# Will this change to a Trainium2 kernel pass its check?

The kernel runs 3 model parts in a row (lintf, moonenc, read2) on the 8 cores of one Trainium2 chip. It is written with Tile and Bass and kept as a source tree under src/, which a build step joins into one file. The check builds it, runs it in the instruction-level simulator with the race detector on, and compares the outputs with a reference. The source before the change passes.

## The change

~~~diff
--- a/src/moonenc/config.py
+++ b/src/moonenc/config.py
@@ -8,5 +8,5 @@
 ROW = 64
 PE_A, AC_A, DV_A, PO_A = 5, 5, 12, 1
 PE_B, AC_B, DV_B = 4, 1, 5
-PE_C, AC_C, DV_C, PO_C = 8, 5, 9, 1
+PE_C, AC_C, DV_C, PO_C = 9, 6, 9, 1
 
--- a/src/moonenc/mlp.py
+++ b/src/moonenc/mlp.py
@@ -12,39 +12,46 @@
     pe0, dv0 = l * C.PE_C, l * C.DV_C
     pe.wait_ge(T.land_mix[l], 16)
     x = M.mixA[:].rearrange("p s e -> p (s e)").rearrange("p (c b) -> p b c", b=4)
-    out = banks.half(K.pairs, 0)
-    mm.turn(pe, K.c.ident, [(out[: C.KP, b * C.OWN : (b + 1) * C.OWN], x[:, b, :]) for b in range(4)]).then_inc(T.peC, 1)
-    dve.wait_ge(T.peC, pe0 + 1)
-    dve.tensor_copy(M.mT[:].rearrange("p b t -> p (b t)"), out[: C.KP, : 4 * C.OWN]).then_inc(T.dvC, 1)
+    for n in range(2):
+        out = banks.half(K.pairs, 6 * n)
+        mm.turn(pe, K.c.ident, [(out[: C.KP, b * C.OWN : (b + 1) * C.OWN], x[:, 2 * n + b, :]) for b in range(2)]).then_inc(T.peC, 1)
+    for n, engine in enumerate((dve, K.act)):
+        src, dst = banks.half(K.pairs, 6 * n)[: C.KP, : 2 * C.OWN], M.mT[:, 2 * n : 2 * n + 2, :].rearrange("p b t -> p (b t)")
+        engine.wait_ge(T.peC, pe0 + n + 1)
+        if n == 0:
+            dve.tensor_copy(dst, src).then_inc(T.dvC, 1)
+        else:
+            K.act.activation(dst, src, AF.Copy).then_inc(T.acC, 1)
     wait_load(K, f"wo{l}")
-    warm.spin(pe, K.c.ident, banks.bank(K.pairs, 6), 2)
+    warm.spin(pe, K.c.ident, banks.bank(K.pairs, 1), 1)
     pe.wait_ge(T.dvC, dv0 + 1)
+    pe.wait_ge(T.acC, l * C.AC_C + 1)
     acc = banks.bank(K.pairs, 1)[: C.OWN, : C.D]
     mm.chain(pe, acc, [(M.mT[:, b, :], M.w["o"][:, b, :]) for b in range(C.KB)]).then_inc(T.peC, 1)
-    dve.wait_ge(T.peC, pe0 + 2)
+    dve.wait_ge(T.peC, pe0 + 3)
     dve.tensor_tensor(M.x[:], acc, M.x0 if l == 0 else M.x[:], OP.add).then_inc(T.dvC, 1)
     dve.wait_ge(T.dvC, dv0 + 2)
     meanwhile()
     normed.rows(K, M.x[:], T.dvC, T.poC, l * C.PO_C, dv0 + 2)
-    normed.turned(K, M.hM, C.GAIN + 2 * l + 1, 1, T.peC, T.acC, T.dvC, pe0 + 2, l * C.AC_C, dv0 + 2)
+    normed.turned(K, M.hM, C.GAIN + 2 * l + 1, 1, T.peC, T.acC, T.dvC, pe0 + 3, l * C.AC_C + 1, dv0 + 2)
 def hidden(K, l):
     pe, act, M, T = K.pe, K.act, K.m, K.mm
     wait_load(K, f"up{l}")
     wait_load(K, f"b_up{l}")
     warm.spin(pe, K.c.ident, banks.bank(K.pairs, 6), 2)
-    pe.wait_ge(T.dvC, l * C.DV_C + 8)
-    pe.wait_ge(T.acC, l * C.AC_C + 2)
     m = 0
     for g, count in enumerate(C.UP):
         acc = banks.bank(K.pairs, 4 + g)
         for n in range(count):
-            pairs = []
-            for b in range(C.KB):
+            for b in normed.ORDER:
+                if m + n == 0:
+                    normed.wait_block(K, b, T.acC, T.dvC, l * C.AC_C + 1, l * C.DV_C + 2)
                 k = C.KP + (b == C.KB - 1)
-                pairs.append((M.up[:k, b, :].rearrange("p (c m) -> p m c", m=C.HB)[:, m + n, :], M.hM[:k, b, :]))
-            last = mm.chain(pe, acc[:, n * C.OWN : (n + 1) * C.OWN], pairs)
+                w = M.up[:k, b, :].rearrange("p (c m) -> p m c", m=C.HB)[:, m + n, :]
+                out = acc[:, n * C.OWN : (n + 1) * C.OWN]
+                last = pe.matmul(out, w, M.hM[:k, b, :], start=b == 0, stop=b == 3, skip_group_check=True)
         last.then_inc(T.peC, 1)
-        act.wait_ge(T.peC, l * C.PE_C + 5 + g)
+        act.wait_ge(T.peC, l * C.PE_C + 6 + g)
         dst = M.hid[:, m : m + count, :].rearrange("p m t -> p (m t)")
         act.activation(dst, acc[:, : count * C.OWN], AF.Gelu_apprx_tanh).then_inc(T.acC, 1)
         m += count
@@ -58,10 +65,10 @@
     wait_load(K, f"dn{l}")
     m = 0
     for g, count in enumerate(C.UP):
-        pe.wait_ge(T.acC, l * C.AC_C + 3 + g)
+        pe.wait_ge(T.acC, l * C.AC_C + 4 + g)
         last = mm.chain(pe, acc, [(M.hid[:, m + n, :], M.dn[:, m + n, :]) for n in range(count)], start=False, stop=g == 2)
         m += count
     last.then_inc(T.peC, 1)
-    dve.wait_ge(T.peC, l * C.PE_C + 8)
+    dve.wait_ge(T.peC, l * C.PE_C + 9)
     dve.tensor_tensor(M.x[:] if l == 0 else M.y[:], acc, M.x[:], OP.add).then_inc(T.dvC, 1)
 
--- a/src/moonenc/normed.py
+++ b/src/moonenc/normed.py
@@ -33,4 +33,7 @@
                 K.dve.tensor_scalar(dst, src, g, None, OP.mult).then_inc(mark, 1)
             else:
                 K.act.activation(dst, src, AF.Copy, scale=g).then_inc(mark, 1)
+ORDER = (0, 2, 1, 3)
+def wait_block(K, b, ac, dv, ac0, dv0):
+    K.pe.wait_ge(dv if b < 2 else ac, dv0 + 5 + b if b < 2 else ac0 + b - 1)
 
--- a/src/moonenc/project.py
+++ b/src/moonenc/project.py
@@ -1,7 +1,8 @@
-from src.common import banks, exchange, mm
+from src.common import banks, exchange
 from src.common.names import AF, OP
 from src.common.stream import RING
 from src.moonenc import config as C
+from src.moonenc import normed
 from src.order import N
 def tables(K):
     pool, c, M = K.pool, K.c, K.mm
@@ -11,12 +12,15 @@
     pool.tensor_copy(c.turn[:, 1], c.turn_raw[:]).then_inc(M.vec, 1)
 def sums(K, l):
     pe, M, T = K.pe, K.m, K.mm
-    pe.wait_ge(T.dvA, l * C.DV_A + 6)
-    pe.wait_ge(T.acA, l * C.AC_A + 2)
     for n, name in enumerate("qkv"):
         load = N[f"m.w{name}{l}"]
         pe.wait_ge(K.ring[load % RING], 16 * (load // RING + 1))
-        mm.chain(pe, banks.bank(K.pairs, 2 + n)[: C.OWN, : C.D], [(M.hT[:, b, :], M.w[name][:, b, :]) for b in range(C.KB)]).then_inc(T.peA, 1)
+        out = banks.bank(K.pairs, 2 + n)[: C.OWN, : C.D]
+        for b in normed.ORDER:
+            if n == 0:
+                normed.wait_block(K, b, T.acA, T.dvA, l * C.AC_A, l * C.DV_A)
+            last = pe.matmul(out, M.hT[:, b, :], M.w[name][:, b, :], start=b == 0, stop=b == 3)
+        last.then_inc(T.peA, 1)
 def turn_by_position(K, l):
     act, dve, pool, M, T = K.act, K.dve, K.pool, K.m, K.mm
     pe0, ac0, dv0 = l * C.PE_A, l * C.AC_A, l * C.DV_A
--- a/src/order.py
+++ b/src/order.py
@@ -10,7 +10,7 @@
     ("lm", "land_h3", 16), ("lm", "out_h", 64), "r.tab0", "m.wq0", "m.wk0", "m.wv0",
     ("lm", "land_p3", 16), ("lm", "out_p", 64), "m.wo0", "r.tab1",
     ("mm", "land_qkv0", 16), ("mm", "out_qkv0", 16), "m.dn0", "m.wq1", "m.wk1", "m.wv1",
-    ("mm", "land_mix0", 16), ("mm", "out_mix0", 16), "r.tab2", ("mm", "peC", 2), "m.wo1", ("mm", "peC", 7), "m.up1", "m.b_up1",
+    ("mm", "land_mix0", 16), ("mm", "out_mix0", 16), "r.tab2", ("mm", "peC", 3), "m.wo1", ("mm", "peC", 8), "m.up1", "m.b_up1",
     ("mm", "land_qkv1", 16), ("mm", "out_qkv1", 16), "m.dn1", "r.tab3",
     ("mm", "land_mix1", 16), ("mm", "out_mix1", 16), "r.tab4", "r.tab5", "r.gate", "r.up", "r.wd", "r.g_m", "r.g_out",
 )
~~~

## Review

The diff moves transposes, copies and semaphore counts in src/moonenc/mlp.py and splits the PSUM output over banks.half(K.pairs, 0) and banks.half(K.pairs, 6). Which waits and increments surround these hunks in the unchanged file, and which banks does it use?

~~~text
$ cat -n src/moonenc/mlp.py | sed -n '1,70p'
1	from src.common import banks, mm, warm
2	from src.common.names import AF, OP, P
3	from src.common.stream import RING
4	from src.moonenc import config as C
5	from src.moonenc import normed
6	from src.order import N
7	def wait_load(K, name):
8	    n = N["m." + name]
9	    K.pe.wait_ge(K.ring[n % RING], 16 * (n // RING + 1))
10	def merge(K, l, meanwhile):
11	    pe, dve, M, T = K.pe, K.dve, K.m, K.mm
12	    pe0, dv0 = l * C.PE_C, l * C.DV_C
13	    pe.wait_ge(T.land_mix[l], 16)
14	    x = M.mixA[:].rearrange("p s e -> p (s e)").rearrange("p (c b) -> p b c", b=4)
15	    out = banks.half(K.pairs, 0)
16	    mm.turn(pe, K.c.ident, [(out[: C.KP, b * C.OWN : (b + 1) * C.OWN], x[:, b, :]) for b in range(4)]).then_inc(T.peC, 1)
17	    dve.wait_ge(T.peC, pe0 + 1)
18	    dve.tensor_copy(M.mT[:].rearrange("p b t -> p (b t)"), out[: C.KP, : 4 * C.OWN]).then_inc(T.dvC, 1)
19	    wait_load(K, f"wo{l}")
20	    warm.spin(pe, K.c.ident, banks.bank(K.pairs, 6), 2)
21	    pe.wait_ge(T.dvC, dv0 + 1)
22	    acc = banks.bank(K.pairs, 1)[: C.OWN, : C.D]
23	    mm.chain(pe, acc, [(M.mT[:, b, :], M.w["o"][:, b, :]) for b in range(C.KB)]).then_inc(T.peC, 1)
24	    dve.wait_ge(T.peC, pe0 + 2)
25	    dve.tensor_tensor(M.x[:], acc, M.x0 if l == 0 else M.x[:], OP.add).then_inc(T.dvC, 1)
26	    dve.wait_ge(T.dvC, dv0 + 2)
27	    meanwhile()
28	    normed.rows(K, M.x[:], T.dvC, T.poC, l * C.PO_C, dv0 + 2)
29	    normed.turned(K, M.hM, C.GAIN + 2 * l + 1, 1, T.peC, T.acC, T.dvC, pe0 + 2, l * C.AC_C, dv0 + 2)
30	def hidden(K, l):
31	    pe, act, M, T = K.pe, K.act, K.m, K.mm
32	    wait_load(K, f"up{l}")
33	    wait_load(K, f"b_up{l}")
34	    warm.spin(pe, K.c.ident, banks.bank(K.pairs, 6), 2)
35	    pe.wait_ge(T.dvC, l * C.DV_C + 8)
36	    pe.wait_ge(T.acC, l * C.AC_C + 2)
37	    m = 0
38	    for g, count in enumerate(C.UP):
39	        acc = banks.bank(K.pairs, 4 + g)
40	        for n in range(count):
41	            pairs = []
42	            for b in range(C.KB):
43	                k = C.KP + (b == C.KB - 1)
44	                pairs.append((M.up[:k, b, :].rearrange("p (c m) -> p m c", m=C.HB)[:, m + n, :], M.hM[:k, b, :]))
45	            last = mm.chain(pe, acc[:, n * C.OWN : (n + 1) * C.OWN], pairs)
46	        last.then_inc(T.peC, 1)
47	        act.wait_ge(T.peC, l * C.PE_C + 5 + g)
48	        dst = M.hid[:, m : m + count, :].rearrange("p m t -> p (m t)")
49	        act.activation(dst, acc[:, : count * C.OWN], AF.Gelu_apprx_tanh).then_inc(T.acC, 1)
50	        m += count
51	    act.preload_act_table(AF.Exp)
52	def second(K, l):
53	    pe, dve, M, T = K.pe, K.dve, K.m, K.mm
54	    acc = banks.bank(K.pairs, 0)[: C.OWN, : C.D]
55	    row = slice(C.ROW, C.ROW + 1)
56	    wait_load(K, "b_dn")
57	    mm.chain(pe, acc, [(K.c.ones[row, : C.OWN], K.c.rows[row, l * C.D : (l + 1) * C.D])], stop=False)
58	    wait_load(K, f"dn{l}")
59	    m = 0
60	    for g, count in enumerate(C.UP):
61	        pe.wait_ge(T.acC, l * C.AC_C + 3 + g)
62	        last = mm.chain(pe, acc, [(M.hid[:, m + n, :], M.dn[:, m + n, :]) for n in range(count)], start=False, stop=g == 2)
63	        m += count
64	    last.then_inc(T.peC, 1)
65	    dve.wait_ge(T.peC, l * C.PE_C + 8)
66	    dve.tensor_tensor(M.x[:] if l == 0 else M.y[:], acc, M.x[:], OP.add).then_inc(T.dvC, 1)
~~~

The diff adds ORDER and wait_block to src/moonenc/normed.py, with thresholds dv0 + 5 + b and ac0 + b - 1. Which engine writes each block in turned, in what order, and with what increments?

~~~text
$ cat -n src/moonenc/normed.py | sed -n '1,40p'
1	from src.common import banks, mm, norm
2	from src.common.names import AF, OP
3	from src.moonenc import config as C
4	def rows(K, x, dv, po, po0, dv0, meanwhile=None):
5	    dve, pool, M = K.dve, K.pool, K.m
6	    var = M.mv[:, 1:2]
7	    norm.moments(dve, M.st, x, C.D).then_inc(dv, 1)
8	    dve.wait_ge(dv, dv0 + 1)
9	    dve.bn_aggr(M.mv[:], M.st[:]).then_inc(dv, 1)
10	    dve.wait_ge(dv, dv0 + 2)
11	    dve.tensor_scalar(var, var, C.EPS, None, OP.add).then_inc(dv, 1)
12	    pool.wait_ge(dv, dv0 + 3)
13	    norm.inverse(pool, M.rstd[:], var, K.c.half[: C.OWN]).then_inc(po, 1)
14	    if meanwhile:
15	        meanwhile()
16	    dve.wait_ge(po, po0 + 1)
17	    norm.center(dve, M.xh[:], x, M.mv[:, 0:1], M.rstd[:]).then_inc(dv, 1)
18	def turned(K, out, gain, pair, pe, ac, dv, pe0, ac0, dv0):
19	    x = K.m.xh[:].rearrange("p (c b) -> p b c", b=4)
20	    K.pe.wait_ge(dv, dv0 + 4)
21	    for n in range(2):
22	        bank = banks.half(K.pairs, 2 * pair + n)
23	        pairs = [(bank[: C.KP, b * C.OWN : (b + 1) * C.OWN], x[:, 2 * n + b, :]) for b in range(2)]
24	        mm.turn(K.pe, K.c.ident, pairs).then_inc(pe, 1)
25	    for n, engine, mark in ((0, K.dve, dv), (1, K.act, ac)):
26	        bank = banks.half(K.pairs, 2 * pair + n)
27	        engine.wait_ge(pe, pe0 + n + 1)
28	        for b in range(2):
29	            src, dst = bank[: C.KP, b * C.OWN : (b + 1) * C.OWN], out[: C.KP, 2 * n + b, :]
30	            at = gain + 4 * (2 * n + b)
31	            g = K.c.cols[: C.KP, at : at + 1]
32	            if n == 0:
33	                K.dve.tensor_scalar(dst, src, g, None, OP.mult).then_inc(mark, 1)
34	            else:
35	                K.act.activation(dst, src, AF.Copy, scale=g).then_inc(mark, 1)
~~~

The diff calls banks.half and banks.bank with numbers 0, 1 and 6 in src/moonenc/mlp.py. Where in src/ are these defined, and who else takes a bank or half of the PSUM pairs?

~~~text
$ grep -rnE 'banks\.|def (bank|half|pair)|pairs' src
src/schedule.py:23:    K.pairs, K.ring, K.c = banks.place(nc), stream.ring(tc), Consts(nc)
src/schedule.py:51:    both = [K.c.ident, K.r.h2A, K.r.tab, K.r.tabT, K.r.tab4, *K.pairs]
src/schedule.py:52:    return [t[:] for t in found + K.pairs], [t[:] for t in own + both if t is not K.r.finA]
src/common/mm.py:1:def chain(pe, out, pairs, start=True, stop=True):
src/common/mm.py:2:    pairs = list(pairs)
src/common/mm.py:3:    for n, (lhsT, rhs) in enumerate(pairs):
src/common/mm.py:4:        last = pe.matmul(out, lhsT, rhs, start=start and n == 0, stop=stop and n == len(pairs) - 1, skip_group_check=True)
src/common/mm.py:6:def turn(pe, ident, pairs):
src/common/mm.py:7:    for out, src in pairs:
src/common/banks.py:4:def bank(pairs, k):
src/common/banks.py:5:    return pairs[k // 2][:, k % 2, :]
src/common/banks.py:6:def half(pairs, k):
src/common/banks.py:7:    return pairs[k // 2][:, k % 2, :].bitcast(BF)
src/moonenc/mlp.py:15:    out = banks.half(K.pairs, 0)
src/moonenc/mlp.py:20:    warm.spin(pe, K.c.ident, banks.bank(K.pairs, 6), 2)
src/moonenc/mlp.py:22:    acc = banks.bank(K.pairs, 1)[: C.OWN, : C.D]
src/moonenc/mlp.py:34:    warm.spin(pe, K.c.ident, banks.bank(K.pairs, 6), 2)
src/moonenc/mlp.py:39:        acc = banks.bank(K.pairs, 4 + g)
src/moonenc/mlp.py:41:            pairs = []
src/moonenc/mlp.py:44:                pairs.append((M.up[:k, b, :].rearrange("p (c m) -> p m c", m=C.HB)[:, m + n, :], M.hM[:k, b, :]))
src/moonenc/mlp.py:45:            last = mm.chain(pe, acc[:, n * C.OWN : (n + 1) * C.OWN], pairs)
src/moonenc/mlp.py:54:    acc = banks.bank(K.pairs, 0)[: C.OWN, : C.D]
src/moonenc/project.py:19:        mm.chain(pe, banks.bank(K.pairs, 2 + n)[: C.OWN, : C.D], [(M.hT[:, b, :], M.w[name][:, b, :]) for b in range(C.KB)]).then_inc(T.peA, 1)
src/moonenc/project.py:23:    qk = K.pairs[1][: C.OWN, :, : C.D].rearrange("p t (h e) -> p t h e", e=C.E)
src/moonenc/project.py:27:    v = banks.bank(K.pairs, 4)[: C.OWN, : C.D].rearrange("p (h e) -> p h e", e=C.E)
src/moonenc/normed.py:22:        bank = banks.half(K.pairs, 2 * pair + n)
src/moonenc/normed.py:23:        pairs = [(bank[: C.KP, b * C.OWN : (b + 1) * C.OWN], x[:, 2 * n + b, :]) for b in range(2)]
src/moonenc/normed.py:24:        mm.turn(K.pe, K.c.ident, pairs).then_inc(pe, 1)
src/moonenc/normed.py:26:        bank = banks.half(K.pairs, 2 * pair + n)
src/moonenc/attend.py:8:    k0, k1, q0, q1 = (banks.half(K.pairs, n)[:52] for n in (4, 5, 7, 6))
src/moonenc/attend.py:10:        pairs = [(out[:, n * P : (n + 1) * P], x[:, i, cols]) for n, i in enumerate(tiles)]
src/moonenc/attend.py:11:        mm.turn(pe, K.c.ident, pairs).then_inc(T.peB, 1)
src/moonenc/attend.py:28:        out = K.pairs[i % 2][:, n, :384]
src/moonenc/attend.py:33:    softmax.minus_max(K.dve, K.m.nm[:, i : i + 1], K.pairs[i % 2][:, :, :384]).then_inc(K.mm.mx, 1)
src/moonenc/attend.py:40:    softmax.exps(act, pr, K.pairs[i % 2][:, :, :384], M.nm[:, i : i + 1], M.rs[:, i : i + 1]).then_inc(T.ex, 1)
src/moonenc/attend.py:48:    out = banks.half(K.pairs, 4 + i % 2)
src/moonenc/attend.py:52:    T, src, dst = K.mm, banks.half(K.pairs, 4 + i % 2)[:, :768], K.m.pT[:, i % 2].rearrange("p t q -> p (t q)")
src/moonenc/attend.py:66:    out = banks.bank(K.pairs, 6)[:, i * 52 : (i + 1) * 52]
src/moonenc/attend.py:74:    out = banks.bank(K.pairs, 6)[:, :312].rearrange("p (i e) -> p i e", e=52)
src/moonenc/attend.py:80:        warm.spin(K.pe, K.c.ident, banks.bank(K.pairs, 7), count)
(98 lines in all)
~~~

The lines of src/moonenc/normed.py show blocks 0 and 1 marked by dve and blocks 2 and 3 by act, matching wait_block; the PSUM list was cut at 40 of 98 lines. The diff shifts peC and acC counts: which lines in src/ increment or wait on peC, acC, PE_C or AC_C, so which absolute counts may have been left unshifted?

~~~text
$ grep -rnE 'peC|acC|dvC|PE_C|AC_C|DV_C' src
src/order.py:13:    ("mm", "land_mix0", 16), ("mm", "out_mix0", 16), "r.tab2", ("mm", "peC", 2), "m.wo1", ("mm", "peC", 7), "m.up1", "m.b_up1",
src/moonenc/config.py:11:PE_C, AC_C, DV_C, PO_C = 8, 5, 9, 1
src/moonenc/mlp.py:12:    pe0, dv0 = l * C.PE_C, l * C.DV_C
src/moonenc/mlp.py:16:    mm.turn(pe, K.c.ident, [(out[: C.KP, b * C.OWN : (b + 1) * C.OWN], x[:, b, :]) for b in range(4)]).then_inc(T.peC, 1)
src/moonenc/mlp.py:17:    dve.wait_ge(T.peC, pe0 + 1)
src/moonenc/mlp.py:18:    dve.tensor_copy(M.mT[:].rearrange("p b t -> p (b t)"), out[: C.KP, : 4 * C.OWN]).then_inc(T.dvC, 1)
src/moonenc/mlp.py:21:    pe.wait_ge(T.dvC, dv0 + 1)
src/moonenc/mlp.py:23:    mm.chain(pe, acc, [(M.mT[:, b, :], M.w["o"][:, b, :]) for b in range(C.KB)]).then_inc(T.peC, 1)
src/moonenc/mlp.py:24:    dve.wait_ge(T.peC, pe0 + 2)
src/moonenc/mlp.py:25:    dve.tensor_tensor(M.x[:], acc, M.x0 if l == 0 else M.x[:], OP.add).then_inc(T.dvC, 1)
src/moonenc/mlp.py:26:    dve.wait_ge(T.dvC, dv0 + 2)
src/moonenc/mlp.py:28:    normed.rows(K, M.x[:], T.dvC, T.poC, l * C.PO_C, dv0 + 2)
src/moonenc/mlp.py:29:    normed.turned(K, M.hM, C.GAIN + 2 * l + 1, 1, T.peC, T.acC, T.dvC, pe0 + 2, l * C.AC_C, dv0 + 2)
src/moonenc/mlp.py:35:    pe.wait_ge(T.dvC, l * C.DV_C + 8)
src/moonenc/mlp.py:36:    pe.wait_ge(T.acC, l * C.AC_C + 2)
src/moonenc/mlp.py:46:        last.then_inc(T.peC, 1)
src/moonenc/mlp.py:47:        act.wait_ge(T.peC, l * C.PE_C + 5 + g)
src/moonenc/mlp.py:49:        act.activation(dst, acc[:, : count * C.OWN], AF.Gelu_apprx_tanh).then_inc(T.acC, 1)
src/moonenc/mlp.py:61:        pe.wait_ge(T.acC, l * C.AC_C + 3 + g)
src/moonenc/mlp.py:64:    last.then_inc(T.peC, 1)
src/moonenc/mlp.py:65:    dve.wait_ge(T.peC, l * C.PE_C + 8)
src/moonenc/mlp.py:66:    dve.tensor_tensor(M.x[:] if l == 0 else M.y[:], acc, M.x[:], OP.add).then_inc(T.dvC, 1)
src/moonenc/plan.py:35:NAMES = ("peA", "acA", "dvA", "poA", "peB", "acB", "dvB", "sc", "mx", "ex", "tn", "evd", "eva", "va", "peC", "acC", "dvC", "poC", "vec")
src/moonenc/program.py:24:        K.dve.wait_ge(K.lm.y if l == 0 else T.dvC, 1 if l == 0 else C.DV_C)
src/read2/plan.py:51:NAMES = ("pe", "ac", "dv", "po", "fp", "fd", "fa", "sc", "mx", "ex", "tn", "ev", "va", "acc", "peC", "acC", "dvC", "sent")
src/read2/program.py:11:    K.dve.wait_ge(K.mm.dvC, 18)
src/read2/combine.py:9:    dve.tensor_reduce(least, minus, AX.X, OP.min).then_inc(T.dvC, 1)
src/read2/combine.py:10:    act.wait_ge(T.dvC, 1)
src/read2/combine.py:11:    act.activation(R.cf[:], minus, AF.Exp, scale=-1.0, bias=least).then_inc(T.acC, 1)
src/read2/combine.py:12:    dve.wait_ge(T.acC, 1)
src/read2/combine.py:13:    dve.scalar_tensor_tensor(R.cs[:], R.cf[:], 1.0, sums, OP.mult, OP.mult, accum_out=total).then_inc(T.dvC, 1)
src/read2/combine.py:14:    dve.wait_ge(T.dvC, 2)
src/read2/combine.py:15:    dve.reciprocal(total, total).then_inc(T.dvC, 1)
src/read2/combine.py:16:    dve.wait_ge(T.dvC, 3)
src/read2/combine.py:17:    dve.tensor_scalar(R.cs[:], R.cf[:], total, None, OP.mult).then_inc(T.dvC, 1)
src/read2/combine.py:18:    dve.wait_ge(T.dvC, 4)
src/read2/combine.py:21:    dve.tensor_tensor(R.wide[:], R.cs[:].unsqueeze(2).to_broadcast(shape), one.unsqueeze(1).to_broadcast(shape), OP.mult).then_inc(T.dvC, 1)
src/read2/combine.py:22:    pe.wait_ge(T.dvC, 5)
src/read2/combine.py:24:    mm.chain(pe, out, [(R.wide[:].rearrange("p s r -> p (s r)"), one)]).then_inc(T.peC, 1)
src/read2/combine.py:25:    dve.wait_ge(T.peC, 1)
(49 lines in all)
~~~

The earlier PSUM list in src/ stopped inside src/moonenc/attend.py. Hazard one is a shared bank 0, 1 or 6 while merge runs with its meanwhile hook. Which users of K.pairs outside src/moonenc exist, and who calls merge, hidden, second and sums?

~~~text
$ grep -rnE 'banks\.(half|bank)\(.*(, [016]\)|2 \*|n\)|i\)|6)|K\.pairs\[|merge\(|hidden\(|second\(|sums\(' src
src/moonenc/mlp.py:10:def merge(K, l, meanwhile):
src/moonenc/mlp.py:15:    out = banks.half(K.pairs, 0)
src/moonenc/mlp.py:20:    warm.spin(pe, K.c.ident, banks.bank(K.pairs, 6), 2)
src/moonenc/mlp.py:22:    acc = banks.bank(K.pairs, 1)[: C.OWN, : C.D]
src/moonenc/mlp.py:30:def hidden(K, l):
src/moonenc/mlp.py:34:    warm.spin(pe, K.c.ident, banks.bank(K.pairs, 6), 2)
src/moonenc/mlp.py:52:def second(K, l):
src/moonenc/mlp.py:54:    acc = banks.bank(K.pairs, 0)[: C.OWN, : C.D]
src/moonenc/project.py:12:def sums(K, l):
src/moonenc/project.py:19:        mm.chain(pe, banks.bank(K.pairs, 2 + n)[: C.OWN, : C.D], [(M.hT[:, b, :], M.w[name][:, b, :]) for b in range(C.KB)]).then_inc(T.peA, 1)
src/moonenc/project.py:23:    qk = K.pairs[1][: C.OWN, :, : C.D].rearrange("p t (h e) -> p t h e", e=C.E)
src/moonenc/normed.py:22:        bank = banks.half(K.pairs, 2 * pair + n)
src/moonenc/normed.py:26:        bank = banks.half(K.pairs, 2 * pair + n)
src/moonenc/attend.py:8:    k0, k1, q0, q1 = (banks.half(K.pairs, n)[:52] for n in (4, 5, 7, 6))
src/moonenc/attend.py:28:        out = K.pairs[i % 2][:, n, :384]
src/moonenc/attend.py:33:    softmax.minus_max(K.dve, K.m.nm[:, i : i + 1], K.pairs[i % 2][:, :, :384]).then_inc(K.mm.mx, 1)
src/moonenc/attend.py:40:    softmax.exps(act, pr, K.pairs[i % 2][:, :, :384], M.nm[:, i : i + 1], M.rs[:, i : i + 1]).then_inc(T.ex, 1)
src/moonenc/attend.py:52:    T, src, dst = K.mm, banks.half(K.pairs, 4 + i % 2)[:, :768], K.m.pT[:, i % 2].rearrange("p t q -> p (t q)")
src/moonenc/attend.py:66:    out = banks.bank(K.pairs, 6)[:, i * 52 : (i + 1) * 52]
src/moonenc/attend.py:74:    out = banks.bank(K.pairs, 6)[:, :312].rearrange("p (i e) -> p i e", e=52)
src/moonenc/program.py:34:        project.sums(K, l)
src/moonenc/program.py:49:            mlp.merge(K, l, lambda: (late.window(K, LC.LATE_WINDOWS[3]), spin(0, 6)))
src/moonenc/program.py:55:            mlp.merge(K, l, lambda: (fill.window(K, WINDOWS[3]), spin(0, 5), K.pe.wait_ge(K.lm.y, 3)))
src/moonenc/program.py:57:        mlp.hidden(K, l)
src/moonenc/program.py:58:        mlp.second(K, l)
src/read2/readout.py:7:    a, b = (banks.half(K.pairs, n) for n in (2, 3))
src/read2/readout.py:23:    out = [K.pairs[g % 2][:, n, :] for n in range(2)]
src/read2/readout.py:34:    softmax.minus_max(dve, out[:, g : g + 1], K.pairs[g % 2][:]).then_inc(T.mx, 1)
src/read2/readout.py:44:    softmax.exps(act, pr, K.pairs[g % 2][:], R.nm[:, g : g + 1], R.gs[:, g : g + 1]).then_inc(T.ex, 1)
src/read2/readout.py:63:    out, total, final = K.pairs[3][:, :, : C.HALF], R.stat[:, 1:2], g == C.GROUPS - 1
src/read2/mlp.py:33:def hidden(K):
src/read2/mlp.py:37:    turned = [banks.half(K.pairs, n)[: C.KP, :384] for n in range(2)]
src/read2/mlp.py:58:    out = banks.half(K.pairs, 3)[: C.KP, :256]
src/read2/mlp.py:68:        acc = banks.bank(K.pairs, 4 + n)[:, : C.HALF]
src/read2/mlp.py:80:    R, z = K.r, K.pairs[0][: C.OWN, :, : C.HALF]
src/read2/mlp.py:87:    z = K.pairs[0][: C.OWN, :, : C.HALF]
src/read2/program.py:15:    mlp.hidden(K)
src/read2/combine.py:33:        acc = banks.bank(K.pairs, n)[: C.OWN, : C.HALF]
src/lintf/norm1.py:50:            out = banks.half(K.pairs, b)[:, :768].rearrange("p (j i c) -> p j i c", j=2, i=3)
src/lintf/mix.py:24:        src = banks.bank(K.pairs, n)[:, : tiles * P].rearrange("p (i t) -> p i t", t=P)
(57 lines in all)
~~~

The cut list showed attend.py lines 66 and 74 using bank 6 and line 33 using pairs 0 and 1. Hazard two is the new transpose into bank 6 over an unread mix sum. Which engine reads bank 6, and what orders that read before the land_mix wait at mlp.py line 13?

~~~text
$ cat -n src/moonenc/attend.py | sed -n '1,80p'
1	from src.common import banks, exchange, mm, softmax, warm
2	from src.common.names import AF, OP, P
3	from src.moonenc import config as C
4	def heads(K, l):
5	    pe, act, dve, M, T = K.pe, K.act, K.dve, K.m, K.mm
6	    x, pe0 = M.qkvA, l * C.PE_B
7	    pe.wait_ge(T.land_qkv[l], 16)
8	    k0, k1, q0, q1 = (banks.half(K.pairs, n)[:52] for n in (4, 5, 7, 6))
9	    for out, tiles, cols in ((k0, range(3), slice(52, 104)), (k1, range(3, 6), slice(52, 104)), (q0, range(1), slice(0, 52)), (q1, range(1, 6), slice(0, 52))):
10	        pairs = [(out[:, n * P : (n + 1) * P], x[:, i, cols]) for n, i in enumerate(tiles)]
11	        mm.turn(pe, K.c.ident, pairs).then_inc(T.peB, 1)
12	    act.wait_ge(T.peB, pe0 + 2)
13	    act.activation(M.kT[:52, 384:], k1[:, :384], AF.Copy).then_inc(T.acB, 1)
14	    for n, (dst, src) in enumerate(((M.kT[:52, :384], k0[:, :384]), (M.qT[:52, :P], q0[:, :P]), (M.qT[:52, P:], q1[:, : 5 * P]))):
15	        dve.wait_ge(T.peB, pe0 + (1, 3, 4)[n])
16	        dve.tensor_copy(dst, src).then_inc(T.dvB, 1)
17	def moved(l, i):
18	    on_act = sum(t <= i for t in C.ON_ACT)
19	    return l * len(C.ON_ACT) + on_act, l * (6 - len(C.ON_ACT)) + i + 1 - on_act
20	def scores(K, l, i):
21	    pe, M, T = K.pe, K.m, K.mm
22	    if i < 2:
23	        pe.wait_ge(T.dvB, l * C.DV_B + 2 + i)
24	        pe.wait_ge(T.acB, l * C.AC_B + 1)
25	    if i >= 2:
26	        pe.wait_ge(T.ex, 6 * l + i - 1)
27	    for n in range(2):
28	        out = K.pairs[i % 2][:, n, :384]
29	        last = pe.matmul(out, M.qT[:, i * P : (i + 1) * P], M.kT[:, n * 384 : (n + 1) * 384], start=True, stop=True)
30	    last.then_inc(T.sc, 1)
31	def row_max(K, l, i):
32	    K.dve.wait_ge(K.mm.sc, 6 * l + i + 1)
33	    softmax.minus_max(K.dve, K.m.nm[:, i : i + 1], K.pairs[i % 2][:, :, :384]).then_inc(K.mm.mx, 1)
34	def weights(K, l, i):
35	    act, M, T = K.act, K.m, K.mm
36	    act.wait_ge(T.mx, 6 * l + i + 1)
37	    if i >= 2:
38	        act.wait_ge(T.tn, 6 * l + i - 1)
39	    pr = M.pr[:, i % 2, :].rearrange("p (n k) -> p n k", n=2)
40	    softmax.exps(act, pr, K.pairs[i % 2][:, :, :384], M.nm[:, i : i + 1], M.rs[:, i : i + 1]).then_inc(T.ex, 1)
41	def turned(K, l, i):
42	    pe, T = K.pe, K.mm
43	    pe.wait_ge(T.ex, 6 * l + i + 1)
44	    if i >= 2:
45	        a, d = moved(l, i - 2)
46	        pe.wait_ge(T.eva, a)
47	        pe.wait_ge(T.evd, d)
48	    out = banks.half(K.pairs, 4 + i % 2)
49	    pr = K.m.pr[:, i % 2, :]
50	    mm.turn(pe, K.c.ident, [(out[:, t * P : (t + 1) * P], pr[:, t * P : (t + 1) * P]) for t in range(6)]).then_inc(T.tn, 1)
51	def out_of_psum(K, l, i):
52	    T, src, dst = K.mm, banks.half(K.pairs, 4 + i % 2)[:, :768], K.m.pT[:, i % 2].rearrange("p t q -> p (t q)")
53	    engine = K.act if i in C.ON_ACT else K.dve
54	    engine.wait_ge(T.tn, 6 * l + i + 1)
55	    if i >= 2:
56	        engine.wait_ge(T.va, 6 * l + i - 1)
57	    if i in C.ON_ACT:
58	        K.act.activation(dst, src, AF.Copy).then_inc(T.eva, 1)
59	    else:
60	        K.dve.tensor_copy(dst, src).then_inc(T.evd, 1)
61	def values(K, l, i):
62	    pe, M, T = K.pe, K.m, K.mm
63	    a, d = moved(l, i)
64	    pe.wait_ge(T.eva, a)
65	    pe.wait_ge(T.evd, d)
66	    out = banks.bank(K.pairs, 6)[:, i * 52 : (i + 1) * 52]
67	    mm.chain(pe, out, [(M.pT[:, i % 2, t, :], M.qkvA[:, t, 104:156]) for t in range(6)]).then_inc(T.va, 1)
68	def divided(K, l):
69	    dve, pool, M, T = K.dve, K.pool, K.m, K.mm
70	    dve.wait_ge(T.ex, 6 * l + 6)
71	    dve.reciprocal(M.rs[:], M.rs[:]).then_inc(T.dvB, 1)
72	    dve.wait_ge(T.va, 6 * l + 6)
73	    dve.wait_ge(T.dvB, l * C.DV_B + 4)
74	    out = banks.bank(K.pairs, 6)[:, :312].rearrange("p (i e) -> p i e", e=52)
75	    dve.tensor_tensor(M.mix[:], out, M.rs[:].unsqueeze(2).to_broadcast([P, 6, 52]), OP.mult).then_inc(T.dvB, 1)
76	    pool.wait_ge(T.dvB, l * C.DV_B + 5)
77	    exchange.scatter(pool, M.mixA[:], M.mix[:], T.land_mix[l], getattr(T, f"out_mix{l}"), "R (S r) i e -> S (i r) R e", r=16)
78	def run(K, l):
79	    def spin(count):
80	        warm.spin(K.pe, K.c.ident, banks.bank(K.pairs, 7), count)
~~~

The lines show attend.py reading bank 6 on dve at lines 74-75, before the scatter at line 77; the grep before them showed a merge call at program.py 49 with late.window. Outside C's own counts, order.py line 13 is the other absolute peC wait. What does program.py run around sums, merge and hidden, with which pair for turned?

~~~text
$ cat -n src/moonenc/program.py | sed -n '1,62p'
1	from src.common import banks, warm
2	from src.lintf import config as LC
3	from src.lintf import late
4	from src.moonenc import attend, mlp, normed, project
5	from src.moonenc import config as C
6	from src.read2 import fill
7	from src.read2.config import WINDOWS
8	def prepare(K):
9	    K.pool.memset(K.m.hM[96:, 3, :], 1.0).then_inc(K.mm.vec, 1)
10	    for n, t in enumerate((K.m.qT, K.m.kT)):
11	        K.pool.wait_ge(K.mm.vec, 3 + n)
12	        K.pool.memset(t[:], 0.0).then_inc(K.mm.vec, 1)
13	def run(K):
14	    M, T = K.m, K.mm
15	    def spin(bank, count):
16	        warm.spin(K.pe, K.c.ident, banks.bank(K.pairs, bank), count)
17	    for n, sends in (("ready", 1), ("mix", 1), ("h", 4), ("p", 4)):
18	        K.pool.wait_ge(getattr(K.lm, "out_" + n), 16 * sends)
19	    K.pool.sem_inc(T.vec, 1)
20	    for e in (K.pe, K.act, K.dve):
21	        e.wait_ge(T.vec, 6)
22	    fill.wait_all(K, K.pe, WINDOWS[0].stop)
23	    for l in range(2):
24	        K.dve.wait_ge(K.lm.y if l == 0 else T.dvC, 1 if l == 0 else C.DV_C)
25	        normed.rows(K, M.x0 if l == 0 else M.x[:], T.dvA, T.poA, l * C.PO_A, l * C.DV_A)
26	        if l == 0:
27	            late.window(K, LC.LATE_WINDOWS[0])
28	            spin(4, 2)
29	        else:
30	            fill.window(K, WINDOWS[1])
31	            spin(4, 4)
32	        normed.turned(K, M.hT, C.GAIN + 2 * l, 0, T.peA, T.acA, T.dvA, l * C.PE_A, l * C.AC_A, l * C.DV_A)
33	        spin(4, 2)
34	        project.sums(K, l)
35	        project.turn_by_position(K, l)
36	        if l == 0:
37	            late.window(K, LC.LATE_WINDOWS[1])
38	            spin(0, 6)
39	            late.send(K, 0)
40	            late.wait_all(K, K.pe, LC.LATE_WINDOWS[1].stop)
41	        else:
42	            fill.window(K, WINDOWS[2])
43	            spin(0, 6)
44	            fill.wait_all(K, K.pe, WINDOWS[2].stop)
45	        attend.run(K, l)
46	        if l == 0:
47	            late.window(K, LC.LATE_WINDOWS[2])
48	            spin(0, 3)
49	            mlp.merge(K, l, lambda: (late.window(K, LC.LATE_WINDOWS[3]), spin(0, 6)))
50	            late.send(K, 1)
51	            late.wait_all(K, K.pe, 12)
52	        else:
53	            late.total(K, 1)
54	            spin(0, 3)
55	            mlp.merge(K, l, lambda: (fill.window(K, WINDOWS[3]), spin(0, 5), K.pe.wait_ge(K.lm.y, 3)))
56	            fill.wait_all(K, K.pe, WINDOWS[3].stop)
57	        mlp.hidden(K, l)
58	        mlp.second(K, l)
~~~

The program.py line 49 from the grep passes late.window(K, LC.LATE_WINDOWS[3]) as the hook that stands between the two dve stages of merge. Hazard three is that bank 4, now written after the first dve mark alone, is still read by act. Which banks and engines does late.window use?

~~~text
$ cat -n src/lintf/late.py | sed -n '1,60p'
1	from src.common import banks, exchange, gaps, mm
2	from src.common.names import AF, OP, P
3	from src.lintf import config as C
4	def columns(n):
5	    return slice(C.NEXT + C.LATE_N * n, C.NEXT + C.LATE_N * (n + 1))
6	def window(K, units):
7	    pe, act, dve, L, M = K.pe, K.act, K.dve, K.l, K.lm
8	    for u in units:
9	        i, at = u // 2, columns(u % 2)
10	        gaps.wait_bank(pe, M.bd, M.ba, C.LATE, u)
11	        acc = banks.bank(K.pairs, C.LATE[u][0])[:, : C.LATE_N]
12	        mm.chain(pe, acc, [(L.hid[:, m, i * P : (i + 1) * P], L.wd[:, m, at]) for m in range(4)]).then_inc(M.bp, 1)
13	        if C.LATE[u][1] == "dve":
14	            dve.wait_ge(M.bp, u + 1)
15	            dve.tensor_copy(L.part[:, i, at], acc).then_inc(M.bd, 1)
16	        else:
17	            act.wait_ge(M.bp, u + 1)
18	            act.activation(L.part[:, i, at], acc, AF.Copy).then_inc(M.ba, 1)
19	def send(K, half):
20	    pool, L, M = K.pool, K.l, K.lm
21	    pool.wait_ge(K.mm.land_qkv0, 16)
22	    gaps.wait_all(pool, M.bd, M.ba, C.LATE, 6 * half + 6)
23	    tiles, at = slice(3 * half, 3 * half + 3), slice(C.NEXT, C.D)
24	    mark = M.land_b1 if half else M.land_b0
25	    exchange.scatter(pool, L.got[:, tiles, at], L.part[:, tiles, at], mark, M.out_b, "R (S r) i c -> S (R r) i c", r=16)
26	def total(K, pair):
27	    pe, dve, L, M, c = K.pe, K.dve, K.l, K.lm, K.c
28	    pe.wait_ge(M.land_b0, 16)
29	    pe.wait_ge(M.land_b1, 16)
30	    row = slice(C.ROW_D, C.ROW_D + 1)
31	    for n in range(2):
32	        at = columns(n)
33	        pairs = [(c.ones[row, :96], c.rows[row, at])] + [(c.pick[:, 80 - 16 * i : 176 - 16 * i], L.got[:, i, at]) for i in range(6)]
34	        acc = banks.bank(K.pairs, 2 * pair + n)[:96, : C.LATE_N]
35	        mm.chain(pe, acc, pairs).then_inc(M.bs, 1)
36	        dve.wait_ge(M.bs, n + 1)
37	        dve.tensor_tensor(L.y[:, at], acc, L.x2[:, at], OP.add).then_inc(M.y, 1)
38	def wait_all(K, engine, units):
39	    gaps.wait_all(engine, K.lm.bd, K.lm.ba, C.LATE, units)
~~~

The late.py lines 9-18 give each unit a bank and a reading engine from LATE, and program.py lines 47-49 place a window and a spin on bank 0 before merge. Which units lie in LATE_WINDOWS[0], [2] and [3], and do they use bank 1, 2, 3, 4 or 6?

~~~text
$ cat -n src/lintf/config.py | sed -n '1,25p'
1	D, TILES, KB, EPS = 1024, 6, 8, 1e-5
2	HALF = 384
3	OWN = 96
4	PIECES = ((0, 1), (1, 1), (2, 2), (4, 2))
5	SENDS = ((0, 2), (2, 2), (4, 1), (5, 1))
6	NEXT, LATE_N = 416, 304
7	LATE = ((5, "act"), (7, "act"), (6, "act"), (5, "act"), (7, "dve"), (6, "act"), (5, "dve"), (7, "dve"), (4, "act"), (5, "dve"), (7, "act"), (6, "act"))
8	LATE_WINDOWS = (range(0, 3), range(3, 7), range(7, 10), range(10, 12))
9	G_A, B_A, G_M, B_M = ([4 * j + v for j in range(8)] for v in range(4))
10	B_UP = 48
11	VEC, VEC_UP = 0, 64
12	ROW_O, ROW_D, ROW_QK = 0, 32, 96
~~~

The program.py lines 30, 42 and 55 call fill.window with WINDOWS, line 22 calls fill.wait_all, and lines 10 and 39 of late.py call gaps. Which banks, engines and waits do fill, its config and gaps use, so that layer 1 can be judged like layer 0?

~~~text
$ grep -rnE 'WINDOWS|LATE|SLOTS|FILL|def wait_bank|def wait_all|wait_bank|def window|gaps\.|\"dve\"|\"act\"|def spin|UP =|for u in|wait_ge\(b|wait_ge\(d|wait_ge\(a' src
src/schedule.py:17:from src.read2.config import FILL
src/schedule.py:65:        fill.wait_all(K, K.pool, len(FILL))
src/common/warm.py:2:def spin(pe, ident, bank, count):
src/common/gaps.py:6:    engine.wait_ge(dve_mark if by == "dve" else act_mark, count)
src/common/gaps.py:7:def wait_all(engine, dve_mark, act_mark, table, units):
src/common/gaps.py:8:    for by, mark in (("dve", dve_mark), ("act", act_mark)):
src/common/gaps.py:10:def wait_bank(engine, dve_mark, act_mark, table, u):
src/moonenc/config.py:5:UP = (5, 5, 3)
src/moonenc/normed.py:8:    dve.wait_ge(dv, dv0 + 1)
src/moonenc/normed.py:10:    dve.wait_ge(dv, dv0 + 2)
src/moonenc/normed.py:12:    pool.wait_ge(dv, dv0 + 3)
src/moonenc/normed.py:20:    K.pe.wait_ge(dv, dv0 + 4)
src/moonenc/attend.py:79:    def spin(count):
src/moonenc/program.py:7:from src.read2.config import WINDOWS
src/moonenc/program.py:15:    def spin(bank, count):
src/moonenc/program.py:22:    fill.wait_all(K, K.pe, WINDOWS[0].stop)
src/moonenc/program.py:27:            late.window(K, LC.LATE_WINDOWS[0])
src/moonenc/program.py:30:            fill.window(K, WINDOWS[1])
src/moonenc/program.py:37:            late.window(K, LC.LATE_WINDOWS[1])
src/moonenc/program.py:40:            late.wait_all(K, K.pe, LC.LATE_WINDOWS[1].stop)
src/moonenc/program.py:42:            fill.window(K, WINDOWS[2])
src/moonenc/program.py:44:            fill.wait_all(K, K.pe, WINDOWS[2].stop)
src/moonenc/program.py:47:            late.window(K, LC.LATE_WINDOWS[2])
src/moonenc/program.py:49:            mlp.merge(K, l, lambda: (late.window(K, LC.LATE_WINDOWS[3]), spin(0, 6)))
src/moonenc/program.py:55:            mlp.merge(K, l, lambda: (fill.window(K, WINDOWS[3]), spin(0, 5), K.pe.wait_ge(K.lm.y, 3)))
src/moonenc/program.py:56:            fill.wait_all(K, K.pe, WINDOWS[3].stop)
src/read2/config.py:6:_WINDOWS = (
src/read2/config.py:7:    ((5, "act"), (6, "dve"), (5, "act"), (6, "dve")),
src/read2/config.py:8:    ((5, "act"), (7, "act"), (6, "act")), ((5, "act"), (7, "dve"), (6, "dve"), (5, "act"), (7, "dve")), ((5, "act"), (7, "act"), (6, "act")),
src/read2/config.py:9:    ((5, "act"), (7, "act"), (6, "act"), (4, "dve"), (5, "act"), (7, "dve"), (6, "act"), (4, "dve"), (5, "dve"), (7, "act")),
src/read2/config.py:10:    ((6, "act"), (7, "dve")), ((6, "act"), (7, "dve"), (6, "dve")),
src/read2/config.py:12:FILL = sum(_WINDOWS, ())
src/read2/config.py:13:_ENDS = [sum(map(len, _WINDOWS[: n + 1])) for n in range(len(_WINDOWS))]
src/read2/config.py:14:WINDOWS = [range(end - len(w), end) for w, end in zip(_WINDOWS, _ENDS)]
src/read2/fill.py:6:def wait_all(K, engine, units):
src/read2/fill.py:7:    gaps.wait_all(engine, K.rm.fd, K.rm.fa, C.FILL, units)
src/read2/fill.py:10:    for u in units:
src/read2/fill.py:12:        gaps.wait_bank(pe, K.rm.fd, K.rm.fa, C.FILL, u)
src/read2/fill.py:15:        out = banks.half(K.pairs, C.FILL[u][0])
src/read2/fill.py:23:    for u in units:
(69 lines in all)
~~~

LATE puts units 7, 8, 9 in banks 7, 4, 5 and units 10, 11 in banks 7, 6; late.wait_all(12) at program.py 51 precedes hidden. From mlp.py line 18 and attend.py line 77: where is mT placed, and how do the scatter and the order list set land_mix and consume peC?

~~~text
$ grep -rnE '\bmT\b|"m\.wo|def scatter|land_mix|ORDER|def wait_all|isinstance|len\(item|on_complete|then_inc\(land|\.bm\b|\"mixA\"|\"h[TM]\"|AF\.Gelu|preload_act|transpose\(|for by|range\(u|def moment|mark_done|collective|recv|all_to|wait_ge\(getattr' src
src/schedule.py:49:            found += v if isinstance(v, list) else list(v.values()) if isinstance(v, dict) else [v]
src/schedule.py:59:        K.act.preload_act_table(AF.Exp)
src/schedule.py:75:            K.pool.wait_ge(getattr(K.mm, "out_" + n), 16)
src/common/mm.py:9:        last = pe.transpose(out, src, ident[:rows, :rows])
src/common/norm.py:2:def moments(dve, st, x, width, chunk=512):
src/common/stream.py:6:        if not isinstance(name, str):
src/common/stream.py:8:            queue.wait_ge(getattr(getattr(K, marks), semaphore), count)
src/common/vectors.py:7:        last = pe.transpose(out, src[:, j, :], c.ident[at : at + n, at : at + n])
src/common/exchange.py:1:def scatter(pool, dst, src, recv, local, pattern, **sizes):
src/common/exchange.py:2:    return pool.remote_dma_broadcast_einops(dst, src, remote_sem=recv, local_sem=local, rearrange=pattern, sizes=sizes or None)
src/common/exchange.py:3:def gather(pool, dst, src, recv, local, pattern, **sizes):
src/common/exchange.py:4:    return pool.remote_dma_broadcast_einops(dst, src, remote_sem=recv, local_sem=local, repeat=pattern, sizes=sizes or None)
src/common/exchange.py:5:def credit(pool, recv, local):
src/common/exchange.py:6:    return pool.remote_sem_update_broadcast(recv, local)
src/common/gaps.py:7:def wait_all(engine, dve_mark, act_mark, table, units):
src/common/gaps.py:8:    for by, mark in (("dve", dve_mark), ("act", act_mark)):
src/common/gaps.py:11:    before = [w for w in range(u) if table[w][0] == table[u][0]]
src/order.py:9:    ("lm", "land_mix", 16), ("lm", "out_mix", 16), "m.up0", "m.b_up0",
src/order.py:11:    ("lm", "land_p3", 16), ("lm", "out_p", 64), "m.wo0", "r.tab1",
src/order.py:13:    ("mm", "land_mix0", 16), ("mm", "out_mix0", 16), "r.tab2", ("mm", "peC", 2), "m.wo1", ("mm", "peC", 7), "m.up1", "m.b_up1",
src/order.py:15:    ("mm", "land_mix1", 16), ("mm", "out_mix1", 16), "r.tab4", "r.tab5", "r.gate", "r.up", "r.wd", "r.g_m", "r.g_out",
src/order.py:17:N = {name: n for n, name in enumerate(EARLY + FIRST + OWN + tuple(x for x in REST if isinstance(x, str)))}
src/moonenc/mlp.py:13:    pe.wait_ge(T.land_mix[l], 16)
src/moonenc/mlp.py:18:    dve.tensor_copy(M.mT[:].rearrange("p b t -> p (b t)"), out[: C.KP, : 4 * C.OWN]).then_inc(T.dvC, 1)
src/moonenc/mlp.py:23:    mm.chain(pe, acc, [(M.mT[:, b, :], M.w["o"][:, b, :]) for b in range(C.KB)]).then_inc(T.peC, 1)
src/moonenc/mlp.py:49:        act.activation(dst, acc[:, : count * C.OWN], AF.Gelu_apprx_tanh).then_inc(T.acC, 1)
src/moonenc/mlp.py:51:    act.preload_act_table(AF.Exp)
src/moonenc/plan.py:12:        self.mixA = z.put("mixA", [OWN, 8, 52], BF)
src/moonenc/plan.py:17:        self.hT = z.put("hT", [KP, KB, OWN], BF)
src/moonenc/plan.py:18:        self.hM = z.put("hM", [KP + 1, KB, OWN], BF)
src/moonenc/plan.py:27:        self.mT = z.put("mT", [KP, KB, OWN], BF)
src/moonenc/plan.py:42:        self.land_mix = [tc.alloc_semaphore(f"m_land_mix{l}", fresh=True) for l in range(2)]
src/moonenc/plan.py:43:        self.land_mix0, self.land_mix1 = self.land_mix
src/moonenc/attend.py:77:    exchange.scatter(pool, M.mixA[:], M.mix[:], T.land_mix[l], getattr(T, f"out_mix{l}"), "R (S r) i e -> S (i r) R e", r=16)
src/moonenc/attend.py:101:    K.act.preload_act_table(AF.Gelu_apprx_tanh)
src/moonenc/program.py:18:        K.pool.wait_ge(getattr(K.lm, "out_" + n), 16 * sends)
src/read2/plan.py:25:        self.hT = z.put("hT", [KP, KB, P], BF)
src/read2/fill.py:6:def wait_all(K, engine, units):
src/build.py:28:        if isinstance(n, (ast.FunctionDef, ast.AsyncFunctionDef, ast.ClassDef)):
src/build.py:30:        elif isinstance(n, (ast.Import, ast.ImportFrom)):
(75 lines in all)
~~~

Fill windows 1 to 3 use banks 5, 6 and 7, so no fill window touches bank 4 in layer 1. Hazard four is an act read of bank 2, 3 or 4 in src/lintf still pending when sums writes that bank. Which lintf lines read these banks, and on which engine?

~~~text
$ grep -rnE 'banks\.(bank|half)|K\.pairs|act\.activation|act\.wait_ge|pe\.wait_ge|K\.act' src/lintf
src/lintf/norm1.py:7:    pe, act, c = K.pe, K.act, K.c
src/lintf/norm1.py:9:        pe.wait_ge(K.ring[N["l." + n] % RING], 16 * (N["l." + n] // RING + 1))
src/lintf/norm1.py:10:    psum = banks.half(K.pairs, 3)
src/lintf/norm1.py:12:    act.wait_ge(K.vec, 1)
src/lintf/norm1.py:19:    dve, pool, act, L, M = K.dve, K.pool, K.act, K.l, K.lm
src/lintf/norm1.py:34:            act.wait_ge(M.dv1, 4 * i + 5)
src/lintf/norm1.py:43:            pe.wait_ge(M.ac1, i + 1)
src/lintf/norm1.py:45:            pe.wait_ge(M.dv1, min(4 * i + 5, 24))
src/lintf/norm1.py:49:                pe.wait_ge(M.ac1, 2 * b + 5)
src/lintf/norm1.py:50:            out = banks.half(K.pairs, b)[:, :768].rearrange("p (j i c) -> p j i c", j=2, i=3)
src/lintf/norm1.py:55:    src = banks.half(K.pairs, j // 2)[:, (j % 2) * C.HALF : (j % 2 + 1) * C.HALF]
src/lintf/norm1.py:58:    act, M = K.act, K.lm
src/lintf/norm1.py:59:    act.wait_ge(K.vec, 2)
src/lintf/norm1.py:60:    act.wait_ge(M.pe1, 3 if g == 0 else 9)
src/lintf/norm1.py:63:        act.activation(dst, src, AF.Identity, scale=gain, bias=bias).then_inc(M.ac1, 1)
src/lintf/mix.py:6:    pe.wait_ge(M.dv1, 33)
src/lintf/mix.py:7:    out = banks.half(K.pairs, 4)
src/lintf/mix.py:15:                out = banks.bank(K.pairs, b + h)[:, at : at + P]
src/lintf/mix.py:24:        src = banks.bank(K.pairs, n)[:, : tiles * P].rearrange("p (i t) -> p i t", t=P)
src/lintf/mix.py:28:    pe, act, L, M = K.pe, K.act, K.l, K.lm
src/lintf/mix.py:29:    act.wait_ge(K.made, 9)
src/lintf/mix.py:30:    act.wait_ge(M.pe2, 1)
src/lintf/mix.py:31:    act.activation(L.ktok[:].rearrange("p c e -> p (c e)"), banks.half(K.pairs, 4)[:, : 5 * P], AF.Copy).then_inc(M.ac2, 1)
src/lintf/mix.py:32:    pe.wait_ge(M.ac2, 1)
src/lintf/mix.py:33:    pe.wait_ge(M.dv1, 34)
src/lintf/mix.py:36:            out = banks.bank(K.pairs, bank)[:, (s - slots[0]) * 130 : (s - slots[0] + 1) * 130]
src/lintf/mix.py:39:        act.wait_ge(M.pe2, 6 + n)
src/lintf/mix.py:40:        src = banks.bank(K.pairs, bank)[:, : len(slots) * 130].rearrange("p (s e) -> p s e", e=130)
src/lintf/mix.py:43:            act.activation(L.state[rows, slots[0] : slots[-1] + 1, cols], src[rows, :, cols], AF.Copy).then_inc(M.ac2, 1)
src/lintf/mix.py:47:        pe.wait_ge(M.dv2, 2 + 2 * g)
src/lintf/mix.py:50:            out = banks.bank(K.pairs, 7 if g == 0 else 4)[:, (i % 3) * 130 : (i % 3 + 1) * 130]
src/lintf/mix.py:52:                pe.wait_ge(M.ac2, 3 if i == 1 else 5)
src/lintf/mix.py:64:        out = banks.bank(K.pairs, 7 if g == 0 else 4)[:, :390].rearrange("p (i h e) -> p i h e", i=3, h=2)
src/lintf/mix.py:73:    pe, act, pool, L, M = K.pe, K.act, K.pool, K.l, K.lm
src/lintf/mix.py:75:        pe.wait_ge(M.dv2, 7 + 3 * g)
src/lintf/mix.py:76:        out = banks.half(K.pairs, g)
src/lintf/mix.py:79:        act.wait_ge(M.pe2, 10 + g)
src/lintf/mix.py:81:        act.activation(dst, out[:, : 3 * P].rearrange("p (i s r) -> p i s r", i=3, r=16), AF.Copy).then_inc(M.ac2, 1)
src/lintf/mlp.py:8:    pe, act, L, M, c = K.pe, K.act, K.l, K.lm, K.c.cols
src/lintf/mlp.py:11:        pe.wait_ge(K.ring[N["l.wu"] % RING], 16 * (N["l.wu"] // RING + 1))
(109 lines in all)
~~~

Lintf reads seen in norm1.py and mix.py hand banks on through act and dve marks, but the list was cut before the last reader of banks 2 to 4. For mT, plan.py 27 shows its shape, not its neighbours, so both points stay open with low weight. exchange.scatter is a remote broadcast into mixA with land_mix as its remote semaphore. The counts, banks and order read otherwise agree.

## Verdict

1. The change splits the mixA transposes over banks 0 and 6, copies mT on dve and act, warms bank 1, and starts sums and hidden block by block.
2. Counts: merge gives peC 3 and acC 1; turned adds peC 2, acC 2; hidden adds 3 and 3; second adds peC 1. Totals are 9 and 6, as in config.py. order.py's 3 and 8 follow the first wo chain and the third up group.
3. Blocks: normed.py 25-35 marks blocks 0, 1 on dve and 2, 3 on act. wait_block names these marks. Order 0, 2, 1, 3 keeps start first and stop last.
4. Bank 6: dve reads it at attend.py 75 before the scatter feeding land_mix, which pe awaits. Act's copy is awaited by the wo chain before later bank 6 writes.
5. Bank 1: softmax reads precede pe's ex waits; late and fill tables use banks 4 to 7.
6. Bank 4 weighs most: unit 8 is read by act, and hidden now starts after a dve mark. late.wait_all(12) at program.py 51 covers it.
7. Act's wait in merge stands after window 2 and before window 3, as pe issues them, so no cycle appears.
8. Open: act readers of banks 2 and 3 left from lintf before sums in layer 0, and mT's neighbours in memory. The vec wait at program.py 17-21 likely covers the first. The outcome is likely a pass.

Forecast: passes.

## The check

~~~text
tile_stack_lintf_moonenc_read2.py: 41 modules, 1676 lines
Relative error of output 0 in the simulator: 3.094e-03
Relative error of output 1 in the simulator: 3.559e-03
Relative error of output 2 in the simulator: 8.811e-03
1 passed
~~~

## What the pass rests on

The changed kernel passed, with errors below 0.009 on the three outputs. The wo chain reads mT blocks 2 and 3, which act now writes, behind one added acC wait. If that wait went, which message would come first, RaceCondition or an uninitialized read?

~~~text
$ grep -rnE 'RaceCondition|race detector|uninitialized|potentially conflicting' docs
(library or docs, not printed)
~~~

The run passed without showing where mT lies, a point left open in the review. The grep over src/ pointed to src/moonenc/plan.py line 27. Which tensors lie around mT?

~~~text
$ cat -n src/moonenc/plan.py | sed -n '1,50p'
1	from src.common.arena import Zone
2	from src.common.names import BF, F32, P
3	from src.moonenc.config import D, HB, HID, KB, KP, OWN
4	class Plan:
5	    def __init__(self, nc, y):
6	        z = Zone(nc, "turnw", "m")
7	        self.w = {n: z.put("w" + n, [KP, KB, D], BF) for n in "qkvo"}
8	        self.up = z.put("up", [KP + 1, KB, HID], BF)
9	        self.dn = z.put("dn", [P, HB, D], BF)
10	        z = Zone(nc, "wo", "m")
11	        self.qkvA = z.put("qkvA", [P, 6, 156], BF, at=12288)
12	        self.mixA = z.put("mixA", [OWN, 8, 52], BF)
13	        z = Zone(nc, "keep", "m", span=21696)
14	        self.x0 = y[:, :D]
15	        self.x = z.put("x", [OWN, D], F32)
16	        self.xh = z.put("xh", [OWN, D], BF)
17	        self.hT = z.put("hT", [KP, KB, OWN], BF)
18	        self.hM = z.put("hM", [KP + 1, KB, OWN], BF)
19	        self.qkv = z.put("qkv", [OWN, 8, 3, 52], BF)
20	        self.qT = z.put("qT", [P, 768], BF)
21	        self.kT = z.put("kT", [P, 768], BF)
22	        self.tmp = z.put("tmp", [OWN, 4, 2, 8, 16], F32)
23	        z.at -= 4096
24	        self.pr = z.put("pr", [P, 2, 768], BF)
25	        self.pT = z.put("pT", [P, 2, 6, P], BF)
26	        self.mix = z.put("mix", [P, 6, 52], BF)
27	        self.mT = z.put("mT", [KP, KB, OWN], BF)
28	        self.hid = z.put("hid", [P, HB, OWN], BF)
29	        self.y = z.put("y", [OWN, D], BF)
30	        self.st = z.put("st", [OWN, 1, 6], F32)
31	        self.mv = z.put("mv", [OWN, 2], F32)
32	        self.rstd = z.put("rstd", [OWN, 1], F32)
33	        self.nm = z.put("nm", [P, 6], F32)
34	        self.rs = z.put("rs", [P, 6], F32)
35	NAMES = ("peA", "acA", "dvA", "poA", "peB", "acB", "dvB", "sc", "mx", "ex", "tn", "evd", "eva", "va", "peC", "acC", "dvC", "poC", "vec")
36	class Marks:
37	    def __init__(self, tc):
38	        for n in NAMES:
39	            setattr(self, n, tc.alloc_semaphore("m_" + n))
40	        self.land_qkv = [tc.alloc_semaphore(f"m_land_qkv{l}", fresh=True) for l in range(2)]
41	        self.land_qkv0, self.land_qkv1 = self.land_qkv
42	        self.land_mix = [tc.alloc_semaphore(f"m_land_mix{l}", fresh=True) for l in range(2)]
43	        self.land_mix0, self.land_mix1 = self.land_mix
44	        self.out_qkv0, self.out_qkv1, self.out_mix0, self.out_mix1 = (tc.alloc_semaphore(f"m_out{n}") for n in range(4))
~~~

The plan.py lines show mT as its own tensor between mix and hid in zone keep, which closes the overlap with these two moonenc neighbours. What does the run report once pe may read mT blocks 2 and 3 without waiting for act?

In merge the act engine now copies mT blocks 2 and 3 out of bank 6, while dve copies blocks 0 and 1. The wait of pe on acC before the wo chain is the order between act's write and the chain's read of these blocks; the dvC wait beside it speaks only for dve. Without it the matmuls of blocks 2 and 3 read mT in SBUF unordered with act's copy, so the kernel should fail with a data race on mT, in layer 0.

~~~diff
--- a/src/moonenc/mlp.py
+++ b/src/moonenc/mlp.py
@@ -25,7 +25,6 @@
     wait_load(K, f"wo{l}")
     warm.spin(pe, K.c.ident, banks.bank(K.pairs, 1), 1)
     pe.wait_ge(T.dvC, dv0 + 1)
-    pe.wait_ge(T.acC, l * C.AC_C + 1)
     acc = banks.bank(K.pairs, 1)[: C.OWN, : C.D]
     mm.chain(pe, acc, [(M.mT[:, b, :], M.w["o"][:, b, :]) for b in range(C.KB)]).then_inc(T.peC, 1)
     dve.wait_ge(T.peC, pe0 + 3)
~~~

The build likely accepts the kernel. The run likely fails with RaceCondition between act's activation Copy at the merge and pe's wo matmul over M.mT; an uninitialized read of mT blocks 2 or 3 is the less likely message.

~~~text
tile_stack_lintf_moonenc_read2.py: 41 modules, 1675 lines
E   concourse.bass_interp.WorkerRaceCondition: Worker process crashed during simulation: 1 (exit code 1), 2 (exit code 1), 5 (exit code 1), 6 (exit code 1), 7 (exit code 1), 8 (exit code 1)
E   Worker 1 raised bass_rust.RaceCondition: Single-core race (core 0)
E   READ(timed_kernel/m_mT_157) without proper synchronization with prior op WRITE(timed_kernel/m_mT_157) which is Activation instruction #85, but this READ is only synchronized with Activation instructions through #83.
E   Prior Instruction I-1565 : ACT Activation wait:S[m_peC]>=2 out=[dt.bfloat16@timed_kernel/m_mT_157_set+192:[[384, 104], [1, 192]]] in=[dt.bfloat16@pair3_set:[[2048, 104], [1, 192]], 0, 1, 0] func=ActivationFunctionType.Copy  update:S[m_acC]++1 layer=timed_kernel
E   Current Instruction I-1571 :  PE Matmult out=[dt.float32@pair0_set+512:[[1024, 96], [1, 416]]] in=[dt.bfloat16@timed_kernel/m_wo_141_set+832:[[1664, 104], [1, 416]], dt.bfloat16@timed_kernel/m_mT_157_set+192:[[384, 104], [1, 96]]] start_tensor_calc=False stop_tensor_calc=False tile_size=(128, 128) tile_position=(0, 0)  layer=timed_kernel
E   Prior WRITE AP: PhysicalAccessPattern(ap=[[384, 104], [1, 192]], offset=192, dtype=dt.bfloat16, dynamic_ap_info=None, memref='timed_kernel/m_mT_157', memsetref='timed_kernel/m_mT_157_set', shape_register=None, bass_ap=None)
E   Current READ AP: PhysicalAccessPattern(ap=[[384, 104], [1, 96]], offset=192, dtype=dt.bfloat16, dynamic_ap_info=None, memref='timed_kernel/m_mT_157', memsetref='timed_kernel/m_mT_157_set', shape_register=None, bass_ap=None)
E   Shadow view of prior WRITE:1113
E   Shadow view of current READ:1120
E   Prior Instruction Traceback:
E     File "test_sim_stack_lintf_moonenc_read2.py", line 1161, in test_tile_stack_lintf_moonenc_read2
E       _rtest()
E     File "test_sim_stack_lintf_moonenc_read2.py", line 867, in test_tile_stack_lintf_moonenc_read2
E       _ret = tile_stack_lintf_moonenc_read2_kernel(tc, ins, outs)
E     File "src/main.py:12, in tile_stack_lintf_moonenc_read2_kernel
E       schedule__run(tc, ins, outs)
E     File "src/schedule.py:62, in schedule__run
E       moonenc_program__run(K)
E     File "src/moonenc/program.py:49, in moonenc_program__run
E       moonenc_mlp__merge(K, l, lambda: (lintf_late__window(K, lintf_config__LATE_WINDOWS[3]), spin(0, 6)))
E     File "src/moonenc/mlp.py:24, in moonenc_mlp__merge
E       K.act.activation(dst, src, common_names__AF.Copy).then_inc(T.acC, 1)
E   Current Instruction Traceback:
E     File "test_sim_stack_lintf_moonenc_read2.py", line 1161, in test_tile_stack_lintf_moonenc_read2
E       _rtest()
E     File "test_sim_stack_lintf_moonenc_read2.py", line 867, in test_tile_stack_lintf_moonenc_read2
E       _ret = tile_stack_lintf_moonenc_read2_kernel(tc, ins, outs)
E     File "src/main.py:12, in tile_stack_lintf_moonenc_read2_kernel
E       schedule__run(tc, ins, outs)
E     File "src/schedule.py:62, in schedule__run
E       moonenc_program__run(K)
E     File "src/moonenc/program.py:49, in moonenc_program__run
E       moonenc_mlp__merge(K, l, lambda: (lintf_late__window(K, lintf_config__LATE_WINDOWS[3]), spin(0, 6)))
E     File "src/moonenc/mlp.py:29, in moonenc_mlp__merge
E       common_mm__chain(pe, acc, [(M.mT[:, b, :], M.w["o"][:, b, :]) for b in range(moonenc_config__KB)]).then_inc(T.peC, 1)
E     File "src/common/mm.py:4, in common_mm__chain
E       last = pe.matmul(out, lhsT, rhs, start=start and n == 0, stop=stop and n == len(pairs) - 1, skip_group_check=True)
E   caused by RuntimeError: in instruction I-1571: OpDebugInfo(OpDebugInfoData { op_name: None, tensorizer_id: None, filename: Some("tile_stack_lintf_moonenc_read2.py"), lineno: Some(347), bass_funcname: Some("common_mm__chain"), kernel_name: Some("test_tile_stack_lintf_moonenc_read2:timed_kernel"), 
E   (The other workers' errors are in this exception's `raised`, and on stderr.)
1 failed
~~~

## Why

In merge of src/moonenc/mlp.py, dve copies blocks 0 and 1 of mT and act copies blocks 2 and 3; pe waits on dvC and on acC before the wo chain reads all four. The changed kernel passed. With that acC wait alone removed, worker 1 raised RaceCondition: the Matmult in layer 0's merge read mT at offset 192, written by act's Copy. The runs bear out this wait; they do not isolate the block-wise waits in sums and hidden, the use of banks 1 and 6, or the shifted counts in src/order.py. In these runs the wo chain held where pe had waited on the mark of each engine that copied part of mT, and raced where act copied two blocks and pe waited on dve's mark but not on act's.

Read before the verdict: src/moonenc/mlp.py:1-70, src/moonenc/normed.py:1-40, src/moonenc/attend.py:1-80, src/moonenc/program.py:1-62, src/lintf/late.py:1-60, src/lintf/config.py:1-25.
